# Will this change to a Trainium2 kernel pass its check?

The kernel runs 3 model parts in a row (sdxl, openelm, qwen317) on the 8 cores of one Trainium2 chip. It is written with Tile and Bass and kept as a source tree under src/, which a build step joins into one file. The check builds it, runs it in the instruction-level simulator with the race detector on, and compares the outputs with a reference. The source before the change passes.

## The change

~~~diff
--- a/src/common/arena.py
+++ b/src/common/arena.py
@@ -14,6 +14,18 @@
         self.bytes = -(-size // 32) * 32
     def meets(self, other):
         return self.first <= other.last and other.first <= self.last
+class Use:
+    def __init__(self, name, buffer, shape, first, last, at=0):
+        self.name, self.buffer, self.shape, self.first, self.last, self.at, self.size = name, buffer, shape, first, last, at, 1
+        for n in shape:
+            self.size *= n
+    def view(self, tile):
+        dims = "abcd"[: len(self.shape)]
+        sizes = dict(zip(dims, self.shape))
+        return tile[:, self.at : self.at + self.size].rearrange(f"p ({' '.join(dims)}) -> p {' '.join(dims)}", **sizes)
+    def meets(self, other):
+        apart = self.at >= other.at + other.size or other.at >= self.at + self.size
+        return self.buffer == other.buffer and not apart and self.first <= other.last and other.first <= self.last
 WEIGHTS = [(1, 1), (1, 0.5), (0.5, 0.5), (2, 1), (1, 2), (0, 1), (1, 0), (0.25, 0.5), (0.5, 1)]
 def pack(regions, capacity=SBUF_BYTES):
     for n, (a, b) in enumerate(WEIGHTS):
@@ -37,11 +49,14 @@
         placed.append(r)
     return {r.name: r for r in regions}
 class Arena:
-    def __init__(self, sbuf, psum, regions):
+    def __init__(self, sbuf, psum, regions, uses):
         self.sbuf, self.psum, self.regions, self.now, self.serial = sbuf, psum, pack(regions), 0, 0
-        self.banks, self.turn = {}, {}
+        self.banks, self.turn, self.uses = {}, {}, {u.name: u for u in uses}
+        for u in uses:
+            for other in uses:
+                assert u is other or not u.meets(other), f"{u.name} and {other.name} meet in {u.buffer}"
     def check(self, name):
-        r = self.regions[name]
+        r = self.uses[name] if name in self.uses else self.regions[name]
         assert r.first <= self.now <= r.last, f"{name} is planned for {ORDER[r.first]} to {ORDER[r.last]}, not {ORDER[self.now]}"
     def tile(self, name):
         r = self.regions[name]
--- a/src/common/core.py
+++ b/src/common/core.py
@@ -12,9 +12,15 @@
         self.tiles = {}
     def tile(self, name):
         self.arena.check(name)
+        use = self.arena.uses.get(name)
+        if use:
+            return use.view(self.tile(use.buffer))
         if name not in self.tiles:
             self.tiles[name] = self.arena.tile(name)
         return self.tiles[name]
+    def whole(self, name):
+        self.arena.check(name)
+        return self.tile(self.arena.uses[name].buffer if name in self.arena.uses else name)
     def bank(self, group, shape, dtype=F32):
         return self.arena.bank(group, shape, dtype)
     def find_index(self):
--- a/src/common/exchange.py
+++ b/src/common/exchange.py
@@ -2,12 +2,14 @@
 from concourse.replica_groups import get_cc_xor_peer_info
 from src.common.core import CORES
 GROUPS = [list(range(CORES))]
+PIECES = {"s_op_all": 2, "s_part_all1": 2, "s_part_all0": 2, "q_part_all": 2}
 class Exchange:
     def __init__(self, k):
         self.k, self.block, self.cc, self.sems, self.flying, self.sent, self.arrivals = k, None, None, {}, [], {}, []
-    def open(self, names, sends):
-        self.close()
-        tiles = [self.k.tile(n) for n in names if ":" not in n]
+    def open(self, sends):
+        uses = self.k.arena.uses.values()
+        names = [f"{u.name}:{n}" if n else u.name for u in uses for n in range(PIECES.get(u.name, 1))]
+        tiles = [self.k.tile(n) for n in dict.fromkeys(u.buffer for u in uses)]
         self.block = self.k.tc.collective(replica_groups=GROUPS, shared_outs=[t[:] for t in tiles], sems=len(names) + sends)
         self.cc = self.block.__enter__()
         self.sems, self.local = dict(zip(names, self.cc.sems)), list(self.cc.sems[len(names) :])
@@ -20,10 +22,9 @@
         waits, self.arrivals = self.arrivals, []
         return [self.sent.get(local, arrival) for local, arrival in waits], [arrival for _, arrival in waits]
     def close(self):
-        if self.block is not None:
-            self.settle()
-            self.block.__exit__(None, None, None)
-            self.block = None
+        self.settle()
+        assert not self.local, f"{len(self.local)} sends less than planned"
+        self.block.__exit__(None, None, None)
     def _broadcast(self, name, src, dst, critical, **form):
         dst, local = self.k.tile(name)[:] if dst is None else dst, self.local.pop()
         inc = self.cc.remote_dma_broadcast_einops(dst, src, remote_sem=self.sems[name], local_sem=local, **form)
--- a/src/openelm/attn.py
+++ b/src/openelm/attn.py
@@ -54,6 +54,5 @@
         hT = k.tile(f"o_h2T{half}")
         k.copy("va"[half], hT[:].rearrange("p (m j) q -> p m j q", m=3), src[:, :, :, half, :])
         k.exchange.gather(f"o_h2T_all{half}", hT[:].rearrange("p n q -> p (n q)"), "R p c -> S p R c", critical=half == 0)
-    k.exchange.settle()
     nc.scalar.copy(k.tile("o_x1")[:], out[:])
 
--- a/src/openelm/ffn.py
+++ b/src/openelm/ffn.py
@@ -12,7 +12,7 @@
     return first, ([part[:, j, :] for j in range(4)], lambda mt: hid[:, mt, :], down, 4, cfg.PIECE)
 def critical(k, half, banks):
     first, second = parts(k, half)
-    reads = [k.tile(n) for n in (f"o_h2T_all{half}", f"o_hid{half}", *(f"o_w{n}{j}" for n in ("gate", "up", "down") for j in range(2)))]
+    reads = [k.whole(n) for n in (f"o_h2T_all{half}", f"o_hid{half}", *(f"o_w{n}{j}" for n in ("gate", "up", "down") for j in range(2)))]
     pipeline.mlp(k, banks, reads, first[0], first[7], [(first, [(k.tile(f"o_part{half}"), second)])])
     send_parts(k, half)
 def background(k, half, banks):
--- a/src/openelm/plan.py
+++ b/src/openelm/plan.py
@@ -1,5 +1,5 @@
 from src.common.core import BF16, F32
-from src.sdxl.plan import region
+from src.sdxl.plan import region, use
 SMALL = [
     region("o_cs_in", [64], BF16, "start", "s_oproj"),
     region("o_cs32", [64], F32, "s_ckv", "s_oproj"),
@@ -16,7 +16,8 @@
     *[region(f"o_wq{n}", [2, 3, 768], BF16, "s_ln3", "o_qkv", "s_ffn1") for n in range(2)],
     region("o_wkv", [2, 4, 3, 192], BF16, "s_ln3", "o_qkv", "s_ffn1"),
     *[region(f"o_wo{n}", [2, 1536], BF16, ("s_ln3", "s_red1")[n // 2], "o_wo", ("s_ffn1", "s_red1")[n // 2]) for n in range(3)],
-    *[region(f"o_w{n}{c}", [2, 3, 448], BF16, "s_red1", "q_ffn", load) for n, load in (("gate", None), ("up", "o_attn")) for c in range(2)],
+    *[region(f"o_wgate{c}", [2, 3, 448], BF16, "s_red1", "q_ffn") for c in range(2)],
+    *[region(f"o_wup{c}", [2, 3, 448], BF16, "o_kv", "q_ffn", "o_attn") for c in range(2)],
     *[region(f"o_wdown{n}", [2, 1536], BF16, "o_in", "q_ffn", ("o_attn", "o_ffn0")[n]) for n in range(2)],
 ]
 WORK = [
@@ -30,7 +31,6 @@
     region("o_qkv", [5, 64], BF16, "o_qkv", "o_kv"),
     region("o_QT", [12, 32], BF16, "o_kv", "o_attn"),
     region("o_kvT", [128], BF16, "o_kv", "o_wo"),
-    region("o_kvT_all", [8, 96], BF16, "s_oproj", "o_attn"),
     region("o_V", [2, 3, 65], BF16, "o_in", "o_attn"),
     region("o_vT", [3, 256], BF16, "o_attn", "o_attn"),
     *[region(f"o_p{n}", [256], BF16, "o_attn", "o_attn") for n in range(3)],
@@ -41,16 +41,21 @@
     region("o_h2", [384], BF16, "o_wo", "o_wo"),
     *[region(f"o_h2T{half}", [12, 16], BF16, "o_wo", "o_red0") for half in range(2)],
     region("o_x1", [384], F32, "o_wo", "q_ffn"),
-    *[region(f"o_h2T_all{half}", [8, 192], BF16, "s_oproj", ("o_ffn0", "q_ffn")[half]) for half in range(2)],
     *[region(f"o_act{n}", [128], BF16, "o_ffn0", "q_ffn") for n in range(4)],
     region("o_hid0", [4, 128], BF16, "o_ffn0", "o_ffn0"),
     region("o_hid1", [4, 128], BF16, "o_ffn0", "q_ffn"),
     region("o_part0", [4, 384], BF16, "o_ffn0", "o_red0"),
     region("o_part1", [4, 384], BF16, "o_ffn0", "q_out"),
-    *[region(f"o_part_all{h}", [8, 384], BF16, "o_ffn0", "q_ffn") for h in range(2)],
     region("o_y0", [384], BF16, "o_red0", "q_out"),
     region("o_y1", [384], BF16, "q_ffn", "end"),
-    *[region(f"o_y_all{h}", [8, 384], BF16, "o_ffn0", "end") for h in range(2)],
 ]
 REGIONS = SMALL + WEIGHTS + WORK
+USES = [
+    use("o_kvT_all", "x_d", [8, 96], "s_red1", "o_attn"),
+    *[use(f"o_h2T_all{half}", "x_e", [8, 192], "s_red1", ("o_ffn0", "q_in")[half], 1536 * half) for half in range(2)],
+    use("o_part_all0", "x_a", [8, 384], "o_in", "o_red0"),
+    use("o_part_all1", "x_d", [8, 384], "o_wo", "q_ffn"),
+    use("o_y_all0", "x_b", [8, 384], "q_in", "end"),
+    use("o_y_all1", "x_e", [8, 384], "q_ffn", "end"),
+]
 
--- a/src/qwen317/ffn.py
+++ b/src/qwen317/ffn.py
@@ -10,7 +10,7 @@
     hT, hid = k.tile("q_hT_all"), k.tile("q_hid")
     rhs = lambda n: hT[:, :, 16 * n : 16 * n + 16]
     acts = [k.tile(f"q_act{n}") for n in range(6)]
-    reads = [hT, hid, *(k.tile(f"q_w{n}{j}") for n in ("gate", "up", "down") for j in range(6))]
+    reads = [k.whole("q_hT_all"), hid, *(k.tile(f"q_w{n}{j}") for n in ("gate", "up", "down") for j in range(6))]
     first = (hid, P, cfg.KT, rhs, lambda i, n, cols: weight(k, i, n, cols), cfg.MTS, ACT.Silu, acts)
     parts = []
     for n in range(2):
--- a/src/qwen317/plan.py
+++ b/src/qwen317/plan.py
@@ -1,5 +1,5 @@
 from src.common.core import BF16, F32
-from src.sdxl.plan import region
+from src.sdxl.plan import region, use
 START = {"gate": ["o_attn"] + ["o_ffn0"] * 5, "up": ["o_ffn0"] * 3 + ["q_in"] * 3}
 LOAD = {("gate", j): ["o_ffn0", "q_in", "q_ffn"][j // 2] for j in range(6)} | {("up", j): "q_ffn" for j in range(6)}
 REGIONS = [
@@ -11,13 +11,15 @@
     region("q_rms_sq", [384], BF16, "q_in", "q_in"),
     region("q_h", [384], BF16, "q_in", "q_in"),
     region("q_hT", [16, 16], BF16, "q_in", "q_ffn"),
-    region("q_hT_all", [8, 256], BF16, "o_ffn0", "q_ffn"),
     region("q_place", [4, 128], BF16, "s_ckv", "q_ffn"),
     *[region(f"q_act{n}", [128], BF16, "q_ffn", "q_ffn") for n in range(6)],
     region("q_hid", [6, 128], BF16, "q_ffn", "q_ffn"),
     *[region(f"q_part{n}", [2, 512], BF16, "q_ffn", "end") for n in range(2)],
-    region("q_part_all", [8, 256], BF16, "q_in", "q_out"),
     region("q_y", [256], BF16, "q_out", "end"),
-    region("q_y_all", [8, 256], BF16, "o_ffn0", "end"),
+]
+USES = [
+    use("q_hT_all", "x_c", [8, 256], "o_ffn0", "q_ffn"),
+    use("q_part_all", "x_a", [8, 256], "q_in", "q_out"),
+    use("q_y_all", "x_c", [8, 256], "q_out", "end"),
 ]
 
--- a/src/schedule.py
+++ b/src/schedule.py
@@ -18,7 +18,7 @@
 from src.qwen317 import plan as q_plan
 from src.sdxl import ckv, crossattn, ffn, ln1, load, oproj, qkv, selfattn
 from src.sdxl import config as cfg
-from src.sdxl.plan import REGIONS
+from src.sdxl.plan import REGIONS, USES
 LOADS = [
     "s_wk", "s_wv", "s_wq", "s_mem", "s_wckv", "s_wo",
     *[f"s_w{n}{j}{part}" for n in ("cq", "co") for part in range(2) for j in range(2)],
@@ -26,7 +26,6 @@
     "o_wq0", "o_wq1", "o_wkv", "o_wo0", "o_wo1", "o_wo2", *[f"o_w{n}{c}" for n in ("gate", "up", "down") for c in range(2)],
     *[f"q_wgate{j}" for j in range(6)], *[f"q_wup{j}" for j in range(6)], *[f"q_wdown{m}" for m in range(6)],
 ]
-LAST = ["o_y_all0", "o_y_all1", "q_y_all"]
 def at(k, stage):
     k.arena.now = AT[stage]
     k.stream.pump()
@@ -40,7 +39,7 @@
     consts.early(k, cfg.EPS)
     qkv.prepare(k)
     load.pad(k)
-    k.exchange.open(["s_kv_peer", "s_op_all", "s_op_all:1", "s_ckv_all"], sends=4)
+    k.exchange.open(sends=19)
     consts.moves(k)
     consts.sums(k)
     small = vectors.load(k) + load.own_rows(k)
@@ -67,8 +66,7 @@
     warm(k, 8)
     resume(k, "s_oproj")
     oproj.self_out(k, x1)
-    h3T, h2T = ["s_h3T_all10", "s_h3T_all11", "s_h3T_all0"], ["o_h2T_all0", "o_h2T_all1"]
-    k.exchange.open([*h3T, "s_part_all1", "s_part_all1:1", "o_kvT_all", *h2T, "s_y_all1", "s_part_all0", "s_part_all0:1"], sends=10)
+    k.exchange.settle()
     at(k, "s_cq")
     crossattn.queries(k)
     at(k, "s_cattn")
@@ -105,12 +103,13 @@
     at(k, "o_wo")
     o_attn.project(k)
     k.filler.drain()
+    k.nc.gpsimd.memset(k.tile("s_y_all0")[:, 0, 0:1], 0.0)
     ffn.send_parts(k, 0)
+    k.exchange.settle(2)
     warm(k, 14)
     resume(k, "o_ffn0")
-    k.exchange.open(["o_part_all0", "q_hT_all", "o_part_all1", "s_y_all0"], sends=3)
     o_ffn.critical(k, 0, "mm")
-    k.exchange.settle()
+    k.exchange.settle(3)
     k.stream.gate(k.exchange.gates())
     ffn.reduce(k, 0, ffn.begin(k, 0, "wide"))
     ffn.send_out(k, 0)
@@ -125,7 +124,6 @@
     k.stream.gate(k.exchange.gates())
     k.filler.drain()
     o_ffn.send_parts(k, 1)
-    k.exchange.open(["q_part_all", "q_part_all:1", *LAST], sends=2)
 def qwen(k):
     at(k, "q_ffn")
     k.arena.set_banks(tr=(0, 1), mm=(2, 3, 6, 7), bg=(4, 5), wide=(0, 1), warm=(4,))
@@ -147,7 +145,7 @@
 def run_all(tc, ins, outs):
     k = Core(tc, ins, outs)
     with tc.sbuf_pool(name="arena", bufs=1) as sbuf, tc.psum_pool(name="banks", bufs=1) as psum, tc.manual_schedule():
-        k.arena = Arena(sbuf, psum, REGIONS + o_plan.REGIONS + q_plan.REGIONS)
+        k.arena = Arena(sbuf, psum, REGIONS + o_plan.REGIONS + q_plan.REGIONS, USES + o_plan.USES + q_plan.USES)
         loads = {**load.weights(k), **o_load.weights(k), **q_load.weights(k)}
         k.stream = Stream(k, [(name, loads[name]) for name in LOADS])
         k.exchange, k.filler, k.sems = Exchange(k), Filler(), Sems(k)
--- a/src/sdxl/ffn.py
+++ b/src/sdxl/ffn.py
@@ -33,9 +33,9 @@
     rhs = lambda c, mt: k.tile(f"s_wdown{mt // 3}")[:, mt % 3, c * 320 : (c + 1) * 320]
     return [part[:, j, :] for j in range(4)], lhs, rhs, cfg.HT, cfg.QUARTER
 def critical(k, banks):
-    names = ["s_h3T_all10", "s_h3T_all11", "s_hid1", *(f"s_w{n}{j}" for n in ("gate", "up", "down") for j in range(2))]
+    names = ["s_h3T_all10", "s_hid1", *(f"s_w{n}{j}" for n in ("gate", "up", "down") for j in range(2))]
     steps = [(hidden(k, 1, half), [(k.tile(f"s_part1{half}"), down(k, 1, half))]) for half in range(2)]
-    pipeline.mlp(k, banks, [k.tile(n) for n in names], k.tile("s_hid1"), [k.tile(f"s_act{n}") for n in range(5)], steps)
+    pipeline.mlp(k, banks, [k.whole(n) for n in dict.fromkeys(names)], k.tile("s_hid1"), [k.tile(f"s_act{n}") for n in range(5)], steps)
     send_parts(k, 1)
     k.exchange.settle()
 def send_parts(k, par):
--- a/src/sdxl/plan.py
+++ b/src/sdxl/plan.py
@@ -1,8 +1,10 @@
-from src.common.arena import Region
+from src.common.arena import Region, Use
 from src.common.core import BF16, F32, P
 from src.common.stages import AT
 def region(name, shape, dtype, first, last, load=None):
     return Region(name, [P, *shape], dtype, AT[first], AT[last], load and AT[load])
+def use(name, buffer, shape, first, last, at=0):
+    return Use(name, buffer, shape, AT[first], AT[last], at)
 CONSTANTS = [
     region("ident", [128], BF16, "start", "end"),
     region("zeros", [512], BF16, "start", "end"),
@@ -45,7 +47,6 @@
     region("s_hT", [10, 256], BF16, "s_ln1", "s_qkv"),
     region("s_QT", [3, 256], BF16, "s_qkv", "s_attn"),
     region("s_kv", [1418], BF16, "start", "s_attn"),
-    region("s_kv_peer", [1418], BF16, "start", "s_attn"),
     *[region(f"s_P{n}", [512], BF16, "s_attn", "s_attn") for n in range(4)],
     *[region(f"s_PT{n}", [4, 128], BF16, "s_attn", "s_attn") for n in range(4)],
     region("s_nmax", [10], F32, "s_attn", "s_attn"),
@@ -53,11 +54,9 @@
     region("s_mix", [2, 320], BF16, "s_attn", "s_attn"),
     *[region(f"s_mixT{par}", [3, 128], BF16, "s_attn", "s_attn") for par in range(2)],
     *[region(f"s_op{par}", [4, 320], BF16, "s_attn", "s_oproj") for par in range(2)],
-    region("s_op_all", [8, 320], BF16, "start", "s_oproj"),
     region("s_own_rows", [2, 2, 128], BF16, "start", "s_oproj"),
     region("s_memT", [16, 128], BF16, "s_attn", "s_ckv"),
     region("s_ckv", [2, 160], BF16, "s_ckv", "s_cq"),
-    region("s_ckv_all", [8, 2, 160], BF16, "start", "s_cattn"),
     *[region(f"s_c{n}", [1280], BF16, "s_cq", "s_cq") for n in "kv"],
     region("s_kcT", [10, 128], BF16, "s_cq", "s_cattn"),
     region("s_Vc", [20, 65], BF16, "s_cq", "s_cattn"),
@@ -78,19 +77,25 @@
     region("s_ln3_small", [32], F32, "s_ln3", "s_ln3"),
     region("s_h3", [640], BF16, "s_ln3", "s_ln3"),
     *[region(f"s_h3T{n}", [10, 32 if n == "0" else 16], BF16, "s_ln3", "s_red1") for n in ("10", "11", "0")],
-    *[region(f"s_h3T_all1{half}", [8, 160], BF16, "s_oproj", "s_ffn1") for half in range(2)],
-    region("s_h3T_all0", [8, 320], BF16, "s_oproj", "o_wo"),
     *[region(f"s_act{n}", [256], BF16, "s_ffn1", "o_wo") for n in range(5)],
     region("s_hid1", [5, 256], BF16, "s_ffn1", "s_ffn1"),
     region("s_hid0", [5, 256], BF16, "s_red1", "o_wo"),
     *[region(f"s_part1{half}", [4, 320], BF16, "s_ffn1", "o_qkv") for half in range(2)],
-    region("s_part_all1", [8, 320], BF16, "s_oproj", "s_red1"),
     *[region(f"s_part0{half}", [4, 320], BF16, "s_red1", "q_in") for half in range(2)],
-    region("s_part_all0", [8, 320], BF16, "s_oproj", "o_red0"),
     region("s_y1", [320], BF16, "s_red1", "o_red0"),
-    region("s_y_all1", [8, 320], BF16, "s_oproj", "o_wo"),
     region("s_y0", [320], BF16, "o_ffn0", "q_ffn"),
-    region("s_y_all0", [8, 320], BF16, "o_ffn0", "end"),
 ]
-REGIONS = CONSTANTS + SMALL + WEIGHTS + WORK
+BUFFERS = [region(name, [n], BF16, "start", "end") for name, n in (("x_a", 3072), ("x_b", 3072), ("x_c", 2560), ("x_d", 3072), ("x_e", 3072), ("x_f", 2560))]
+REGIONS = CONSTANTS + SMALL + WEIGHTS + WORK + BUFFERS
+USES = [
+    use("s_kv_peer", "x_f", [1418], "start", "s_attn"),
+    use("s_op_all", "x_a", [8, 320], "start", "s_oproj"),
+    use("s_ckv_all", "x_b", [8, 2, 160], "start", "s_cattn"),
+    *[use(f"s_h3T_all1{half}", "x_d", [8, 160], "s_oproj", "s_ffn1", 1280 * half) for half in range(2)],
+    use("s_h3T_all0", "x_c", [8, 320], "s_oproj", "o_wo"),
+    use("s_part_all1", "x_a", [8, 320], "s_cq", "s_red1"),
+    use("s_part_all0", "x_b", [8, 320], "s_co", "o_red0"),
+    use("s_y_all1", "x_f", [8, 320], "s_oproj", "o_attn"),
+    use("s_y_all0", "x_f", [8, 320], "o_wo", "end"),
+]
 
~~~

## Review

The change replaces several collective blocks with one block over six shared buffers. The question for this look is how the exchange code opens blocks, sends, counts arrivals and settles before the change.

~~~text
$ cat -n src/common/exchange.py | sed -n '1,70p'
1	from concourse import mybir
2	from concourse.replica_groups import get_cc_xor_peer_info
3	from src.common.core import CORES
4	GROUPS = [list(range(CORES))]
5	class Exchange:
6	    def __init__(self, k):
7	        self.k, self.block, self.cc, self.sems, self.flying, self.sent, self.arrivals = k, None, None, {}, [], {}, []
8	    def open(self, names, sends):
9	        self.close()
10	        tiles = [self.k.tile(n) for n in names if ":" not in n]
11	        self.block = self.k.tc.collective(replica_groups=GROUPS, shared_outs=[t[:] for t in tiles], sems=len(names) + sends)
12	        self.cc = self.block.__enter__()
13	        self.sems, self.local = dict(zip(names, self.cc.sems)), list(self.cc.sems[len(names) :])
14	    def settle(self, count=None):
15	        now, self.flying = (self.flying, []) if count is None else (self.flying[:count], self.flying[count:])
16	        for name, local, inc, src in now:
17	            assert self.k.arena.regions[name].last >= self.k.arena.now, f"{name} is gone, its packets may not be"
18	            self.sent[local] = self.cc.wait_inc(local, inc, acquire_for_writing=[src], block_collective=True)
19	    def gates(self):
20	        waits, self.arrivals = self.arrivals, []
21	        return [self.sent.get(local, arrival) for local, arrival in waits], [arrival for _, arrival in waits]
22	    def close(self):
23	        if self.block is not None:
24	            self.settle()
25	            self.block.__exit__(None, None, None)
26	            self.block = None
27	    def _broadcast(self, name, src, dst, critical, **form):
28	        dst, local = self.k.tile(name)[:] if dst is None else dst, self.local.pop()
29	        inc = self.cc.remote_dma_broadcast_einops(dst, src, remote_sem=self.sems[name], local_sem=local, **form)
30	        self._announce(name, inc, local, self.k.nc.gpsimd.remote_dma_broadcast_local_sem_inc, src, dst, critical)
31	    def _announce(self, name, inc, local, local_inc, src, dst, critical=True):
32	        source = next(n for n, t in self.k.tiles.items() if t.tensor.name == src.tensor.name)
33	        self.flying.append((source, local, local_inc, src))
34	        arrival = self.cc.wait_inc(self.sems[name], inc, acquire=[dst])
35	        if critical:
36	            self.arrivals.append((local, arrival))
37	    def gather(self, name, src, pattern, dst=None, critical=True):
38	        self._broadcast(name, src, dst, critical, repeat=pattern)
39	    def scatter(self, name, src, pattern, dst=None, critical=True):
40	        self._broadcast(name, src, dst, critical, rearrange=pattern)
41	    def swap(self, name, src):
42	        dst, sem, local = self.k.tile(name)[:], self.sems[name], self.local.pop()
43	        for arm in self.k.tc.SwitchCoreId([mybir.EngineType.Pool], n=128):
44	            peer = get_cc_xor_peer_info(arm.logical, 1)
45	            engines = bin(peer.peer_dma_mask).count("1")
46	            self.cc.remote_dma(dst, src, remote_sem=sem, local_sem=local, pid=peer.peer_pid, routing_id=peer.peer_routing_id, dma_engine_mask=peer.peer_dma_mask)
47	        self._announce(name, engines, local, engines, src, dst)
48	    def to_first(self, name, src):
49	        dst, sem = self.k.tile(name)[0 : src.shape[0]], self.sems[name]
50	        for arm in self.k.tc.SwitchCoreId([mybir.EngineType.Pool], n=128):
51	            rank = arm.logical % CORES
52	            if rank:
53	                peer = get_cc_xor_peer_info(arm.logical, rank)
54	                self.cc.remote_dma(dst[:, rank, :], src, remote_sem=sem, pid=peer.peer_pid, routing_id=peer.peer_routing_id, dma_engine_mask=peer.peer_dma_mask)
55	            else:
56	                peers = [get_cc_xor_peer_info(arm.logical + r, r) for r in range(1, CORES)]
57	                self.k.nc.gpsimd.tensor_copy(dst[:, 0, :], src)
58	                self.cc.wait_inc(sem, sum(bin(p.peer_dma_mask).count("1") for p in peers), acquire=[dst])
~~~

Those lines showed open at line 8 closing the old block and creating a collective, settle at line 14 waiting on local semaphores, and to_first at line 48 using no local semaphore. The question for this look is in what order the first part of src/schedule.py opens blocks and gates before the change.

~~~text
$ cat -n src/schedule.py | sed -n '18,97p'
18	from src.qwen317 import plan as q_plan
19	from src.sdxl import ckv, crossattn, ffn, ln1, load, oproj, qkv, selfattn
20	from src.sdxl import config as cfg
21	from src.sdxl.plan import REGIONS
22	LOADS = [
23	    "s_wk", "s_wv", "s_wq", "s_mem", "s_wckv", "s_wo",
24	    *[f"s_w{n}{j}{part}" for n in ("cq", "co") for part in range(2) for j in range(2)],
25	    *[f"s_w{n}{j}" for n in ("gate", "up", "down") for j in range(2)],
26	    "o_wq0", "o_wq1", "o_wkv", "o_wo0", "o_wo1", "o_wo2", *[f"o_w{n}{c}" for n in ("gate", "up", "down") for c in range(2)],
27	    *[f"q_wgate{j}" for j in range(6)], *[f"q_wup{j}" for j in range(6)], *[f"q_wdown{m}" for m in range(6)],
28	]
29	LAST = ["o_y_all0", "o_y_all1", "q_y_all"]
30	def at(k, stage):
31	    k.arena.now = AT[stage]
32	    k.stream.pump()
33	def resume(k, stage):
34	    k.stream.gate(k.exchange.gates())
35	    at(k, stage)
36	def sdxl(k):
37	    load.columns(k)
38	    k.find_index()
39	    load.x_tiles(k)
40	    consts.early(k, cfg.EPS)
41	    qkv.prepare(k)
42	    load.pad(k)
43	    k.exchange.open(["s_kv_peer", "s_op_all", "s_op_all:1", "s_ckv_all"], sends=4)
44	    consts.moves(k)
45	    consts.sums(k)
46	    small = vectors.load(k) + load.own_rows(k)
47	    k.later = o_load.rope_inputs(k) + o_load.mask_inputs(k) + o_load.gains(k)
48	    k.nc.gpsimd.tensor_copy(k.tile("s_cols32")[:], k.tile("s_cols")[:])
49	    k.stream.pump(until="s_wq")
50	    k.stream.small = small
51	    k.arena.set_banks(tr=(0, 1, 6, 7), warm=(5,))
52	    at(k, "s_ln1")
53	    k.stream.flush()
54	    warm(k, 16)
55	    ln1.run(k)
56	    at(k, "s_qkv")
57	    k.arena.set_banks(tr=(0, 1), mm=(2, 3, 4, 5), acc=(6, 7), stat=(7,), row=(2, 3, 4, 5), wide_row=(2, 4), warm=(6,))
58	    qkv.run(k)
59	    at(k, "s_attn")
60	    selfattn.attend(k)
61	    k.arena.now = AT["s_ckv"]
62	    ckv.project(k)
63	    x1 = oproj.begin(k)
64	    o_load.rope(k)
65	    o_load.mask(k)
66	    q_inputs.place(k)
67	    warm(k, 8)
68	    resume(k, "s_oproj")
69	    oproj.self_out(k, x1)
70	    h3T, h2T = ["s_h3T_all10", "s_h3T_all11", "s_h3T_all0"], ["o_h2T_all0", "o_h2T_all1"]
71	    k.exchange.open([*h3T, "s_part_all1", "s_part_all1:1", "o_kvT_all", *h2T, "s_y_all1", "s_part_all0", "s_part_all0:1"], sends=10)
72	    at(k, "s_cq")
73	    crossattn.queries(k)
74	    at(k, "s_cattn")
75	    crossattn.attend(k)
76	    at(k, "s_co")
77	    oproj.cross_out(k)
78	    at(k, "s_ln3")
79	    ffn.norm_and_gather(k)
80	    resume(k, "s_ffn1")
81	    k.arena.set_banks(tr=(0, 1), mm=(4, 5, 2, 3), wide=(6,), stat=(7,), warm=(7,))
82	    y1 = ffn.begin(k, 1, "wide")
83	    warm(k, 12)
84	    ffn.critical(k, "mm")
85	    resume(k, "s_red1")
86	    k.arena.set_banks(tr=(0, 1), mm=(2, 3, 6), bg=(4, 5), wide=(6, 3), acc=(7,), stat=(7,), warm=(7,))
87	    k.filler.add(ffn.background(k, 0, "bg"))
88	    k.filler.take(4)
89	    warm(k, 2)
90	    ffn.reduce(k, 1, y1)
91	def openelm(k):
92	    k.arena.now = AT["o_in"]
93	    o_load.pad(k)
94	    k.stream.pump()
95	    k.nc.gpsimd.memset(k.tile("o_V")[:, :, :, 64:65], 1.0)
96	    o_inputs.run(k)
97	    at(k, "o_qkv")
~~~

The rest of src/schedule.py is needed beside its first part. The question for this look is which sends, settles and closes follow line 97 through the end of the run.

~~~text
$ cat -n src/schedule.py | sed -n '98,175p'
98	    o_qkv.run(k)
99	    at(k, "o_kv")
100	    o_qkv.share_kv(k)
101	    ffn.send_out(k, 1)
102	    resume(k, "o_attn")
103	    ffn.store(k, 1)
104	    o_attn.attend(k)
105	    at(k, "o_wo")
106	    o_attn.project(k)
107	    k.filler.drain()
108	    ffn.send_parts(k, 0)
109	    warm(k, 14)
110	    resume(k, "o_ffn0")
111	    k.exchange.open(["o_part_all0", "q_hT_all", "o_part_all1", "s_y_all0"], sends=3)
112	    o_ffn.critical(k, 0, "mm")
113	    k.exchange.settle()
114	    k.stream.gate(k.exchange.gates())
115	    ffn.reduce(k, 0, ffn.begin(k, 0, "wide"))
116	    ffn.send_out(k, 0)
117	    k.filler.add(o_ffn.background(k, 1, "bg"))
118	    k.filler.take(3)
119	    y1 = o_ffn.begin(k, 0, "wide")
120	    at(k, "o_red0")
121	    o_ffn.total(k, 0, y1)
122	    at(k, "q_in")
123	    q_inputs.run(k, y1)
124	    k.exchange.settle()
125	    k.stream.gate(k.exchange.gates())
126	    k.filler.drain()
127	    o_ffn.send_parts(k, 1)
128	    k.exchange.open(["q_part_all", "q_part_all:1", *LAST], sends=2)
129	def qwen(k):
130	    at(k, "q_ffn")
131	    k.arena.set_banks(tr=(0, 1), mm=(2, 3, 6, 7), bg=(4, 5), wide=(0, 1), warm=(4,))
132	    q_ffn.run(k)
133	    sent = k.exchange.cc.last_trigger
134	    k.exchange.to_first("o_y_all0", k.tile("o_y0")[0:64])
135	    y2 = q_ffn.begin(k)
136	    y1 = o_ffn.begin(k, 1, "bg")
137	    o_ffn.total(k, 1, y1)
138	    k.nc.vector.tensor_copy(k.tile("o_y1")[0:64], y1)
139	    warm(k, 12)
140	    k.exchange.to_first("o_y_all1", k.tile("o_y1")[0:64])
141	    ffn.store(k, 0, "sa", behind=sent)
142	    o_ffn.store(k, 0, "sa")
143	    o_ffn.store(k, 1, "a")
144	    at(k, "q_out")
145	    q_ffn.finish(k, y2)
146	    q_ffn.store(k)
147	def run_all(tc, ins, outs):
148	    k = Core(tc, ins, outs)
149	    with tc.sbuf_pool(name="arena", bufs=1) as sbuf, tc.psum_pool(name="banks", bufs=1) as psum, tc.manual_schedule():
150	        k.arena = Arena(sbuf, psum, REGIONS + o_plan.REGIONS + q_plan.REGIONS)
151	        loads = {**load.weights(k), **o_load.weights(k), **q_load.weights(k)}
152	        k.stream = Stream(k, [(name, loads[name]) for name in LOADS])
153	        k.exchange, k.filler, k.sems = Exchange(k), Filler(), Sems(k)
154	        sdxl(k)
155	        openelm(k)
156	        qwen(k)
157	        k.exchange.close()
~~~

The lines of src/schedule.py showed sends of 4, 10, 3 and 2 in four blocks, with settles at lines 113 and 124, and to_first in the qwen part. The question for this look is where each send, settle, gate, to_first, swap, gather and scatter stands in src/.

~~~text
$ grep -rnE 'exchange\.|send_parts|send_out|share_kv' src
src/sdxl/selfattn.py:50:    k.exchange.scatter(name, k.tile(f"s_op{par}")[:], "R (S q) j c -> S (j q) R c", dst=dst)
src/sdxl/selfattn.py:75:    k.exchange.settle()
src/sdxl/selfattn.py:83:    k.exchange.settle()
src/sdxl/ckv.py:18:    k.exchange.gather("s_ckv_all", own[:].rearrange("p t c -> p (t c)"), "R p c -> S p R c", dst=k.tile("s_ckv_all")[:].rearrange("p r t c -> p r (t c)"), critical=False)
src/sdxl/ffn.py:20:        k.exchange.gather(f"s_h3T_all{name}", own[:].rearrange("p k n -> p (k n)"), "R p c -> S p R c", critical=par == 1)
src/sdxl/ffn.py:21:    k.exchange.settle()
src/sdxl/ffn.py:39:    send_parts(k, 1)
src/sdxl/ffn.py:40:    k.exchange.settle()
src/sdxl/ffn.py:41:def send_parts(k, par):
src/sdxl/ffn.py:44:        k.exchange.scatter(name, k.tile(f"s_part{par}{half}")[:], "R (S q) j c -> S (j q) R c", dst=dst, critical=par == 1)
src/sdxl/ffn.py:56:def send_out(k, par):
src/sdxl/ffn.py:57:    k.exchange.to_first(f"s_y_all{par}", k.tile(f"s_y{par}")[:])
src/sdxl/qkv.py:27:    k.exchange.swap("s_kv_peer", kv[:])
src/sdxl/qkv.py:28:    k.exchange.arrivals.clear()
src/qwen317/inputs.py:34:    k.exchange.gather("q_hT_all", hT[:].rearrange("p n q -> p (n q)"), "R p c -> S p R c")
src/qwen317/ffn.py:24:        k.exchange.scatter(name, src, "R (S q) j c -> S (j q) R c", dst=k.tile("q_part_all")[64 * n : 64 * n + 64, :, :])
src/qwen317/ffn.py:33:    k.exchange.to_first("q_y_all", y[:])
src/schedule.py:34:    k.stream.gate(k.exchange.gates())
src/schedule.py:43:    k.exchange.open(["s_kv_peer", "s_op_all", "s_op_all:1", "s_ckv_all"], sends=4)
src/schedule.py:71:    k.exchange.open([*h3T, "s_part_all1", "s_part_all1:1", "o_kvT_all", *h2T, "s_y_all1", "s_part_all0", "s_part_all0:1"], sends=10)
src/schedule.py:100:    o_qkv.share_kv(k)
src/schedule.py:101:    ffn.send_out(k, 1)
src/schedule.py:108:    ffn.send_parts(k, 0)
src/schedule.py:111:    k.exchange.open(["o_part_all0", "q_hT_all", "o_part_all1", "s_y_all0"], sends=3)
src/schedule.py:113:    k.exchange.settle()
src/schedule.py:114:    k.stream.gate(k.exchange.gates())
src/schedule.py:116:    ffn.send_out(k, 0)
src/schedule.py:124:    k.exchange.settle()
src/schedule.py:125:    k.stream.gate(k.exchange.gates())
src/schedule.py:127:    o_ffn.send_parts(k, 1)
src/schedule.py:128:    k.exchange.open(["q_part_all", "q_part_all:1", *LAST], sends=2)
src/schedule.py:133:    sent = k.exchange.cc.last_trigger
src/schedule.py:134:    k.exchange.to_first("o_y_all0", k.tile("o_y0")[0:64])
src/schedule.py:140:    k.exchange.to_first("o_y_all1", k.tile("o_y1")[0:64])
src/schedule.py:157:        k.exchange.close()
src/openelm/attn.py:51:    k.exchange.settle()
src/openelm/attn.py:56:        k.exchange.gather(f"o_h2T_all{half}", hT[:].rearrange("p n q -> p (n q)"), "R p c -> S p R c", critical=half == 0)
src/openelm/attn.py:57:    k.exchange.settle()
src/openelm/ffn.py:17:    send_parts(k, half)
src/openelm/ffn.py:22:def send_parts(k, half):
(43 lines in all)
~~~

Hazards: remote overwrite in x_a to x_f, x_f under the store and its narrow memset, sources under settle(2) and settle(3), slot count, packing. What do sends, reduce and store in src/sdxl/ffn.py do?

~~~text
$ cat -n src/sdxl/ffn.py | sed -n '1,75p'
1	from src.common import mlp, pipeline
2	from src.common.core import ACT, P
3	from src.common.linear import chain
4	from src.common.norms import layer_norm_pair
5	from src.common.order import warm
6	from src.common.rows import halves, strides, turned
7	from src.common.vectors import bias_row, column
8	from src.sdxl import config as cfg
9	def norm_and_gather(k):
10	    x2, h3 = k.tile("s_x2"), k.tile("s_h3")
11	    layer_norm_pair(k, halves(h3), halves(x2), cfg.EPS, "s_ln3", lambda: warm(k, 3), lambda: warm(k, 6))
12	    turn = turned(k, strides(h3, 5))[:].rearrange("p m (j h r q) -> p (m j) h r q", j=2, h=2, r=2)
13	    tmp = k.tile("s_ln3_t")
14	    view = lambda ap: ap.rearrange("p k (h q) -> p k h q", q=16)
15	    for name, halves_of in (("10", slice(0, 1)), ("11", slice(1, 2)), ("0", slice(0, 2))):
16	        own, par, n = k.tile(f"s_h3T{name}"), int(name[0]), 16 * (halves_of.stop - halves_of.start)
17	        gain, bias = (column(k, f"sdxl_{v}_m", "vectors5").unsqueeze(2).to_broadcast([P, 10, n]) for v in "gb")
18	        k.nc.vector.tensor_mul(view(tmp[:, :, 0:n]), turn[:, :, halves_of, par, :], view(gain))
19	        k.nc.vector.tensor_add(own[:], tmp[:, :, 0:n], bias)
20	        k.exchange.gather(f"s_h3T_all{name}", own[:].rearrange("p k n -> p (k n)"), "R p c -> S p R c", critical=par == 1)
21	    k.exchange.settle()
22	def hidden(k, par, half=None):
23	    hT = k.tile("s_h3T_all0" if half is None else f"s_h3T_all1{half}")
24	    lo, tokens = (0, 256) if half is None else (128 * half, 128)
25	    own = lambda t: t[..., lo : lo + tokens]
26	    rhs = lambda n: hT[:, :, 16 * n : 16 * n + 16] if half is not None else hT[:, :, n * 32 : (n + 1) * 32].rearrange("p r (h q) -> p h r q", h=2)
27	    weight = lambda i, n, cols: k.tile(f"s_w{('gate', 'up')[i]}{n % 2}")[:, n // 2, cols]
28	    acts, bias = [own(k.tile(f"s_act{n}")) for n in range(5)], tuple(column(k, f"sdxl_b_{n}") for n in ("gate", "up"))
29	    return k.tile(f"s_hid{par}")[:, :, lo : lo + tokens], tokens, cfg.KT, rhs, weight, range(0, cfg.HID, P), ACT.Gelu_apprx_tanh, acts, bias
30	def down(k, par, half):
31	    hid, part = k.tile(f"s_hid{par}"), k.tile(f"s_part{par}{half}")
32	    lhs = lambda mt: hid[:, mt, half * P : (half + 1) * P]
33	    rhs = lambda c, mt: k.tile(f"s_wdown{mt // 3}")[:, mt % 3, c * 320 : (c + 1) * 320]
34	    return [part[:, j, :] for j in range(4)], lhs, rhs, cfg.HT, cfg.QUARTER
35	def critical(k, banks):
36	    names = ["s_h3T_all10", "s_h3T_all11", "s_hid1", *(f"s_w{n}{j}" for n in ("gate", "up", "down") for j in range(2))]
37	    steps = [(hidden(k, 1, half), [(k.tile(f"s_part1{half}"), down(k, 1, half))]) for half in range(2)]
38	    pipeline.mlp(k, banks, [k.tile(n) for n in names], k.tile("s_hid1"), [k.tile(f"s_act{n}") for n in range(5)], steps)
39	    send_parts(k, 1)
40	    k.exchange.settle()
41	def send_parts(k, par):
42	    for half, name in enumerate((f"s_part_all{par}", f"s_part_all{par}:1")):
43	        dst = k.tile(f"s_part_all{par}")[64 * half : 64 * half + 64, :, :]
44	        k.exchange.scatter(name, k.tile(f"s_part{par}{half}")[:], "R (S q) j c -> S (j q) R c", dst=dst, critical=par == 1)
45	def begin(k, par, group):
46	    ps, x2, row = k.bank(group, [P, cfg.QUARTER]), k.tile("s_x2"), bias_row(k, "sdxl_b_down")
47	    for jj in range(2):
48	        k.nc.tensor.matmul(ps[:], k.spread[:, 2 * par + jj, :], x2[:, jj * 320 : (jj + 1) * 320], start=jj == 0, stop=False)
49	    for j4 in range(4):
50	        k.nc.tensor.matmul(ps[32 * j4 : 32 * j4 + 32, :], k.ones[0:1, 0:32], row[:, j4 * 320 : (j4 + 1) * 320], start=False, stop=False)
51	    return ps
52	def reduce(k, par, ps):
53	    got, y = k.tile(f"s_part_all{par}"), k.tile(f"s_y{par}")
54	    chain(k.nc, ps[:], ((k.by_piece[:], got[:, r, :]) for r in range(8)), first=False)
55	    k.nc.vector.tensor_copy(y[:], ps[:])
56	def send_out(k, par):
57	    k.exchange.to_first(f"s_y_all{par}", k.tile(f"s_y{par}")[:])
58	def store(k, par, engines="s", behind=None):
59	    every = k.tile(f"s_y_all{par}")
60	    rows = k.outs[0].rearrange("(h s q r) n -> r h q s n", h=2, s=8, r=2)
61	    for j4 in range(4):
62	        for half in range(2):
63	            at = 32 * j4 + 16 * half
64	            k.store(rows[par, half, :, :, j4 * 320 : (j4 + 1) * 320], every[at : at + 16, :, :], engines[half % len(engines)], behind)
65	def background(k, par, banks):
66	    yield from mlp.hidden(k, banks, *hidden(k, par))
67	    for half in range(2):
68	        yield from mlp.down(k, banks, *down(k, par, half))
~~~

Lines 61 to 64 of src/sdxl/ffn.py showed eight stores of 16 partitions each over all ranks, and line 54 a PE chain reading every rank. The sends read their sources from regions, and the settles were moved in the change. The question for this look is what lines 35 to 60 of src/openelm/attn.py send and settle.

~~~text
$ cat -n src/openelm/attn.py | sed -n '1,60p'
1	from src.common.core import ACT, ALU, BF16, P, X
2	from src.common.norms import rms_split
3	from src.common.rows import strides, turned
4	from src.openelm import config as cfg
5	from src.openelm.inputs import rows
6	from src.openelm.qkv import turn_values
7	def attend(k):
8	    nc, QT, kvT, V, mask = k.nc, k.tile("o_QT"), k.tile("o_kvT_all"), k.tile("o_V"), k.tile("o_mask")
9	    small, pT, mix = k.tile("o_small"), k.tile("o_pT"), k.tile("o_mix")
10	    banks = [k.bank("mm", [P, 256]) for _ in range(3)]
11	    for u in range(3):
12	        nc.tensor.matmul(banks[u][:], k.ident[:], mask[:], start=True, stop=False)
13	    for u in range(3):
14	        q = QT[:64, 4 * u : 4 * u + 4, :].rearrange("e h n -> e (h n)")
15	        nc.tensor.matmul(banks[u][:], q, kvT[:64, :, 32 * u : 32 * u + 32], start=False, stop=True)
16	    vT, got = k.tile("o_vT"), kvT[64:128, :, :].rearrange("p r (u n) -> p r u n", u=3)
17	    nc.gpsimd.tensor_copy(vT[64:128, :, :].rearrange("p u (r n) -> p r u n", n=32), got)
18	    for u in range(3):
19	        nc.vector.tensor_reduce(out=small[:, u : u + 1], in_=banks[u][:], axis=X, op=ALU.max, negate=True)
20	        nc.scalar.activation(k.tile(f"o_p{u}")[:], banks[u][:], ACT.Exp, bias=small[:, u : u + 1], scale=1.0)
21	    turn_values(k)
22	    k.filler.take(1)
23	    outs = k.bank("acc", [P, 3, 65])
24	    for u in range(3):
25	        tr = k.bank("tr", [P, 2, P], BF16)
26	        for kt in range(2):
27	            nc.tensor.transpose(tr[:, kt, :], k.tile(f"o_p{u}")[:, kt * P : (kt + 1) * P], k.ident[:])
28	        k.copy("vav"[u], pT[:, 2 * u : 2 * u + 2, :], tr[:])
29	    for u in range(3):
30	        for kt in range(2):
31	            nc.tensor.matmul(outs[:, u, :], pT[:, 2 * u + kt, :], V[:, kt, u, :], start=kt == 0, stop=kt == 1)
32	    nc.vector.reciprocal(small[:, 4:7], outs[:, :, 64])
33	    nc.vector.tensor_mul(mix[:], outs[:, :, 0:64], small[:, 4:7].unsqueeze(2).to_broadcast([P, 3, 64]))
34	    k.filler.take(1)
35	def project(k):
36	    nc, mix, mT = k.nc, k.tile("o_mix"), k.tile("o_mixT")
37	    out = k.bank("wide", [P, cfg.PIECE])
38	    rows(k, out, False)
39	    ps = k.bank("tr", [P, 3, P], BF16)
40	    for u in range(3):
41	        nc.tensor.transpose(ps[:64, u, :], mix[:, u, :], k.ident[:])
42	    src = ps[:64, :, :].rearrange("p u (t s n) -> p (u t) s n", s=2, n=32)
43	    nc.vector.tensor_copy(mT[0:64, :, :], src[:, :, 0, :])
44	    nc.scalar.copy(mT[64:128, :, :], src[:, :, 1, :])
45	    for t in range(6):
46	        for j in range(4):
47	            rhs = k.tile(f"o_wo{t // 2}")[:, t % 2, cfg.PIECE * j : cfg.PIECE * (j + 1)]
48	            nc.tensor.matmul(out[32 * j : 32 * j + 32, :], mT[:, t, :], rhs, start=False, stop=t == 5)
49	    h2 = k.tile("o_h2")
50	    rms_split(k, h2[:], out[:], cfg.EPS, cfg.WIDTH, [(k.sums[32], slice(0, cfg.PIECE))], "o_rms2", k.tile("o_row_g_m")[:], meanwhile=lambda: k.filler.take(1))
51	    k.exchange.settle()
52	    src = turned(k, strides(h2, 3))[:].rearrange("p m (j h q) -> p m j h q", j=4, h=2)
53	    for half in range(2):
54	        hT = k.tile(f"o_h2T{half}")
55	        k.copy("va"[half], hT[:].rearrange("p (m j) q -> p m j q", m=3), src[:, :, :, half, :])
56	        k.exchange.gather(f"o_h2T_all{half}", hT[:].rearrange("p n q -> p (n q)"), "R p c -> S p R c", critical=half == 0)
57	    k.exchange.settle()
58	    nc.scalar.copy(k.tile("o_x1")[:], out[:])
~~~

The openelm part and its reads of x_a, x_d and x_e decide several reuses. The question for this look is which engines read o_h2T_all and o_part_all in src/openelm/ffn.py, and where its sends stand.

~~~text
$ cat -n src/openelm/ffn.py | sed -n '1,55p'
1	from src.common import mlp, pipeline
2	from src.common.core import ACT, P
3	from src.common.linear import chain
4	from src.openelm import config as cfg
5	def parts(k, half):
6	    hT, hid, part = k.tile(f"o_h2T_all{half}"), k.tile(f"o_hid{half}"), k.tile(f"o_part{half}")
7	    rhs = lambda n: hT[:, :, 16 * n : 16 * n + 16]
8	    weight = lambda i, n, cols: k.tile(f"o_w{('gate', 'up')[i]}{n % 4 // 2}")[:, n % 2, n // 4, cols]
9	    down = lambda c, mt: k.tile(f"o_wdown{mt // 2}")[:, mt % 2, cfg.PIECE * c : cfg.PIECE * (c + 1)]
10	    acts = [k.tile(f"o_act{n}") for n in range(4)]
11	    first = (hid, P, cfg.KT, rhs, weight, cfg.MTS, ACT.Silu, acts)
12	    return first, ([part[:, j, :] for j in range(4)], lambda mt: hid[:, mt, :], down, 4, cfg.PIECE)
13	def critical(k, half, banks):
14	    first, second = parts(k, half)
15	    reads = [k.tile(n) for n in (f"o_h2T_all{half}", f"o_hid{half}", *(f"o_w{n}{j}" for n in ("gate", "up", "down") for j in range(2)))]
16	    pipeline.mlp(k, banks, reads, first[0], first[7], [(first, [(k.tile(f"o_part{half}"), second)])])
17	    send_parts(k, half)
18	def background(k, half, banks):
19	    first, second = parts(k, half)
20	    yield from mlp.hidden(k, banks, *first)
21	    yield from mlp.down(k, banks, *second)
22	def send_parts(k, half):
23	    part = k.tile(f"o_part{half}")
24	    k.exchange.scatter(f"o_part_all{half}", part[:], "R (S q) j c -> S (j q) R c", dst=k.tile(f"o_part_all{half}")[0:64, :, :], critical=half == 0)
25	def begin(k, half, group):
26	    ps = k.bank(group, [P, cfg.PIECE])[0:64]
27	    k.nc.tensor.matmul(ps, k.tile("o_pick")[:, half, :], k.tile("o_x1")[:], start=True, stop=False)
28	    return ps
29	def total(k, half, ps):
30	    got = k.tile(f"o_part_all{half}")
31	    chain(k.nc, ps, ((k.ident[0:64, 0:64], got[0:64, r, :]) for r in range(8)), first=False)
32	def store(k, half, engines="s", behind=None):
33	    every, rows = k.tile(f"o_y_all{half}"), k.outs[1].rearrange("(h s q) n -> h q s n", h=2, s=8)
34	    for j in range(4):
35	        k.store(rows[half, :, :, j * cfg.PIECE : (j + 1) * cfg.PIECE], every[16 * j : 16 * j + 16, :, :], engines[j % len(engines)], behind)
~~~

The last reuse of x_a and x_c happens in the qwen part. The question for this look is which lines of src/qwen317/ffn.py read q_hT_all and q_part_all, and where the final send and store stand.

~~~text
$ cat -n src/qwen317/ffn.py | sed -n '1,50p'
1	from src.common import pipeline
2	from src.common.core import ACT, P
3	from src.common.linear import chain
4	from src.qwen317 import config as cfg
5	from src.qwen317.inputs import residual
6	def weight(k, which, n, cols):
7	    j, m = (n % 4, n // 4) if n < 12 else (4, n - 12) if n < 15 else (5, 0)
8	    return k.tile(f"q_w{('gate', 'up')[which]}{j}")[:, m, cols]
9	def run(k):
10	    hT, hid = k.tile("q_hT_all"), k.tile("q_hid")
11	    rhs = lambda n: hT[:, :, 16 * n : 16 * n + 16]
12	    acts = [k.tile(f"q_act{n}") for n in range(6)]
13	    reads = [hT, hid, *(k.tile(f"q_w{n}{j}") for n in ("gate", "up", "down") for j in range(6))]
14	    first = (hid, P, cfg.KT, rhs, lambda i, n, cols: weight(k, i, n, cols), cfg.MTS, ACT.Silu, acts)
15	    parts = []
16	    for n in range(2):
17	        part = k.tile(f"q_part{n}")
18	        down = lambda c, mt, n=n: k.tile(f"q_wdown{mt}")[:, 1024 * n + 512 * c : 1024 * n + 512 * c + 512]
19	        parts.append((part, ([part[:, c, :] for c in range(2)], lambda mt: hid[:, mt, :], down, len(cfg.MTS), 512)))
20	    turns = [[0, 4, 8], [1, 5, 9], [2, 6, 10], [3, 7, 11], [12, 13, 14, 15]]
21	    pipeline.mlp(k, "mm", reads, hid, acts, [(first, parts)], together=2, turns=turns)
22	    for n, name in enumerate(("q_part_all", "q_part_all:1")):
23	        src = k.tile(f"q_part{n}")[:].rearrange("p c n -> p (c n)").rearrange("p (j n) -> p j n", n=cfg.PIECE)
24	        k.exchange.scatter(name, src, "R (S q) j c -> S (j q) R c", dst=k.tile("q_part_all")[64 * n : 64 * n + 64, :, :])
25	def begin(k):
26	    ps = k.bank("wide", [P, cfg.PIECE])
27	    residual(k, ps)
28	    return ps
29	def finish(k, ps):
30	    nc, got, y = k.nc, k.tile("q_part_all"), k.tile("q_y")
31	    chain(nc, ps[:], ((k.ident[:], got[:, r, :]) for r in range(8)), first=False)
32	    nc.vector.tensor_copy(y[:], ps[:])
33	    k.exchange.to_first("q_y_all", y[:])
34	def store(k):
35	    every, rows = k.tile("q_y_all"), k.outs[2].rearrange("(s q) n -> q s n", s=8)
36	    for j in range(8):
37	        k.store(rows[:, :, j * cfg.PIECE : (j + 1) * cfg.PIECE], every[16 * j : 16 * j + 16, :, :], "sa"[j % 2])
~~~

The tile lookup and the store helper belong to src/common/core.py, which the change edits. The question for this look is whether stores run on one core or on all, and how Core.tile names and caches tiles.

~~~text
$ cat -n src/common/core.py | sed -n '1,75p'
1	from concourse import mybir
2	from src.common.order import after
3	BF16, F32 = mybir.dt.bfloat16, mybir.dt.float32
4	ACT = mybir.ActivationFunctionType
5	ALU = mybir.AluOpType
6	X = mybir.AxisListType.X
7	P = 128
8	CORES = 8
9	class Core:
10	    def __init__(self, tc, ins, outs):
11	        self.tc, self.nc, self.ins, self.outs = tc, tc.nc, ins, outs
12	        self.tiles = {}
13	    def tile(self, name):
14	        self.arena.check(name)
15	        if name not in self.tiles:
16	            self.tiles[name] = self.arena.tile(name)
17	        return self.tiles[name]
18	    def bank(self, group, shape, dtype=F32):
19	        return self.arena.bank(group, shape, dtype)
20	    def find_index(self):
21	        self.pid, self.pool_pid, self.act_pid = (e.partition_id() for e in (self.nc.sync, self.nc.gpsimd, self.nc.scalar))
22	    def store(self, out, in_, engine="s", behind=None):
23	        queue, pid = {"s": (self.nc.sync, self.pid), "a": (self.nc.scalar, self.act_pid)}[engine]
24	        made = queue.dma_start(out=out, in_=in_, cond=pid == 0)
25	        if behind is not None:
26	            after(self.tc, made.ins, behind.ins, "stores must not hold up an exchange")
27	    def copy(self, engine, out, in_):
28	        return (self.nc.scalar.copy if engine == "a" else self.nc.vector.tensor_copy)(out, in_)
~~~

Lines 22 to 25 of src/common/core.py showed that only core 0 executes a store. The send of q_hT_all and its place on the engines decide the reuse of x_a and x_c. The question for this look is which engines produce q_hT in src/qwen317/inputs.py after o_ffn.total.

~~~text
$ cat -n src/qwen317/inputs.py | sed -n '1,45p'
1	from src.common.core import P
2	from src.common.norms import rms_split
3	from src.common.rows import strides, turned
4	from src.common.vectors import column
5	from src.qwen317 import config as cfg
6	def moves():
7	    out, at = {}, 0
8	    while at < 2048:
9	        src = at % 1536
10	        n = min(256 - at % 256, 384 - src % 384)
11	        out.setdefault((at % 256, src % 384, n), []).append((at // 256, src // 384))
12	        at += n
13	    return sorted(out.items())
14	def place(k):
15	    k.nc.gpsimd.memset(k.tile("q_place")[:], 0.0)
16	    for n, (_, blocks) in enumerate(moves()):
17	        for to, frm in blocks:
18	            k.nc.gpsimd.tensor_copy(k.tile("q_place")[0:64, n, 16 * to : 16 * to + 16], k.ident[0:64, 16 * frm : 16 * frm + 16])
19	def residual(k, ps):
20	    y = k.tile("o_y0")[0:64]
21	    for n, ((to, frm, count), _) in enumerate(moves()):
22	        assert n or (to, count) == (0, cfg.PIECE)
23	        k.nc.tensor.matmul(ps[:, to : to + count], k.tile("q_place")[0:64, n, :], y[:, frm : frm + count], start=n == 0, stop=False)
24	def run(k, total):
25	    nc, y, h, w = k.nc, k.tile("o_y0")[0:64], k.tile("q_h")[0:64], k.tile("q_weigh")[0:64]
26	    parts = [(w[:, 0, :], slice(0, 128)), (w[:, 1, :], slice(128, 384))]
27	    rms_split(k, h, total, cfg.EPS, cfg.WIDTH, parts, "q_rms", copy=y, meanwhile=lambda: k.filler.take(1))
28	    hT, ps, gain = k.tile("q_hT"), turned(k, [*strides(h, 3), h[:, 0:P]]), column(k, "qwen317_g_m", "vectors3").rearrange("p (m j) -> p m j", j=5)
29	    src = ps[:].rearrange("p m (j n) -> p m j n", j=4)
30	    out = hT[:, 0:12, :].rearrange("p (m j) q -> p m j q", m=3)
31	    nc.vector.tensor_mul(out, src[:, 0:3], gain[:, :, 0:4].unsqueeze(3).to_broadcast([P, 3, 4, 16]))
32	    nc.vector.tensor_mul(hT[:, 12:15, :], src[:, 0:3, 0, :], gain[:, :, 4:5].to_broadcast([P, 3, 16]))
33	    nc.vector.tensor_scalar_mul(hT[:, 15, :], src[:, 3, 1, :], column(k, "qwen317_g_m"))
34	    k.exchange.gather("q_hT_all", hT[:].rearrange("p n q -> p (n q)"), "R p c -> S p R c")
~~~

The lines showed rms_split, PE turns and vector writes before the send of q_hT_all. o_kvT_all now overwrites bytes of s_h3T_all10 in x_d. The question for this look is which engines build o_kvT before share_kv sends it, so that the order behind the PE chain of reduce is known.

~~~text
$ cat -n src/openelm/qkv.py | sed -n '1,60p'
1	from src.common.core import ACT, ALU, BF16, P, X
2	from src.openelm import config as cfg
3	def run(k):
4	    nc, hT, wkv = k.nc, k.tile("o_h1T"), k.tile("o_wkv")
5	    ps = k.bank("wide", [P, 320])
6	    for n in range(cfg.KT):
7	        (m, j), lhs = divmod(n, 4), hT[:, n // 4, n % 4 * 32 : n % 4 * 32 + 32]
8	        last = n == cfg.KT - 1
9	        for u in range(4):
10	            nc.tensor.matmul(ps[32 * u : 32 * u + 32, 0:192], lhs, k.tile(f"o_wq{j // 2}")[:, j % 2, m, 192 * u : 192 * u + 192], start=n == 0, stop=False)
11	        for u in range(4):
12	            v = min(u, 2)
13	            nc.tensor.matmul(ps[32 * u : 32 * u + 32, 192:320], lhs, wkv[:, :, j, m, 64 * v : 64 * v + 64], start=False, stop=last)
14	    k.tiles["o_qkv_ps"] = ps
15	    nc.scalar.activation(k.tile("o_sq")[:, 3, :], ps[:, 192:256], ACT.Square, accum_out=k.tile("o_qk_small")[:, 3:4])
16	    nc.scalar.copy(k.tile("o_qkv")[:, 4, :], ps[:, 256:320])
17	    rotate(k, ps, slice(3, 4))
18	    k.filler.take(1)
19	def rotate(k, ps, heads):
20	    nc, s, n = k.nc, k.tile("o_qk_small"), heads.stop - heads.start
21	    qk = ps[:, 64 * heads.start : 64 * heads.stop].rearrange("p (h e) -> p h e", e=64)
22	    xr, t1, t2, out = (k.tile(f"o_{name}")[:, heads, :] for name in ("xr", "t1", "t2", "qkv"))
23	    cos, sin = (k.tile("o_rope")[:, i, heads, :] for i in range(2))
24	    var, rstd = s[:, 4 + heads.start : 4 + heads.stop], s[:, 8 + heads.start : 8 + heads.stop]
25	    nc.vector.tensor_scalar(out=var, in0=s[:, heads], scalar1=1.0 / cfg.DIM, scalar2=cfg.EPS, op0=ALU.mult, op1=ALU.add)
26	    nc.gpsimd.tensor_tensor(out=rstd, in0=var, in1=k.minus_half[:].to_broadcast([P, n]), op=ALU.pow)
27	    nc.vector.tensor_mul(t1, qk, cos)
28	    nc.vector.tensor_mul(t2[:, :, 0:32], qk[:, :, 32:64], sin[:, :, 0:32])
29	    nc.vector.tensor_mul(t2[:, :, 32:64], qk[:, :, 0:32], sin[:, :, 32:64])
30	    nc.vector.tensor_add(xr, t1, t2)
31	    nc.vector.tensor_mul(out, xr, rstd.unsqueeze(2).to_broadcast([P, n, 64]))
32	def share_kv(k):
33	    nc, qkv, kvT = k.nc, k.tile("o_qkv"), k.tile("o_kvT")
34	    pk = k.bank("tr", [P, P], BF16)
35	    nc.tensor.transpose(pk[:], qkv[:, 3:5, :].rearrange("p a e -> p (a e)"), k.ident[:])
36	    nc.vector.tensor_copy(kvT[:], pk[:])
37	    k.exchange.gather("o_kvT_all", kvT[:, 0:96], "R p c -> S p R c")
38	    ps, sq = k.tiles["o_qkv_ps"], k.tile("o_sq")
39	    nc.scalar.activation(sq[:, 0:3, :], ps[:, 0:192].rearrange("p (h e) -> p h e", e=64), ACT.Square)
40	    nc.scalar.activation(k.tile("o_small")[:, 7:8], k.minus_half[:], ACT.Exp)
41	    nc.vector.tensor_reduce(out=k.tile("o_qk_small")[:, 0:3], in_=sq[:, 0:3, :], axis=X, op=ALU.add)
42	    rotate(k, ps, slice(0, 3))
43	    k.filler.take(2)
44	    pq = k.bank("tr", [P, 3, P], BF16)
45	    for h in range(3):
46	        nc.tensor.transpose(pq[:64, h, :], qkv[:, h, :], k.ident[:])
47	    QT = k.tile("o_QT")
48	    nc.scalar.copy(QT[:64, :, :].rearrange("e (u h) n -> e h u n", h=3), pq[:64, :, :].rearrange("e h (u n) -> e h u n", u=4))
49	    k.filler.take(3)
50	def turn_values(k):
51	    nc, vT, V = k.nc, k.tile("o_vT"), k.tile("o_V")
52	    pv = k.bank("tr", [P, 2, 3, 64], BF16)
53	    for kt in range(2):
54	        for u in range(3):
55	            nc.tensor.transpose(pv[:, kt, u, :], vT[64:128, u, kt * P : (kt + 1) * P], k.ident[64:128, 64:128])
56	    nc.scalar.copy(V[:, :, :, 0:64], pv[:])
~~~

share_kv transposes on PE at line 35, after the reduce. 24 names plus 19 sends in one block stay open, as does the packing of regions. The question for the check is whether these two open points, or anything unseen, refuse the kernel.

## Verdict

1. The change puts arrivals in x_a to x_f under one collective.
2. x_d: o_kvT_all replaces s_h3T_all1. The sender's PE transpose for kvT (openelm/qkv.py 35) comes after its PE chain over s_part_all1 (sdxl/ffn.py 54), which needs parts sent after the peers' reads. o_part_all1 needs the peers' h2T, sent after attention.
3. x_a, x_e, x_c: each later send needs parts, h3T, h2T or hT from the peers, produced after their reads, by data or PE order. x_b: s_part_all0 needs h3T; o_y_all0 follows the q_part sends on Pool.
4. x_f weighs most: s_y_all0 could overwrite s_y_all1 under core 0's DMA stores. The eight stores (sdxl/ffn.py 61-64) cover 128 partitions including rank 0; the new memset touches column 0 of all, so Pool waits for them before send_parts(0). Peers' y0 needs those parts.
5. settle(2) takes both h2T sends, settle(3) both s_part0 and o_part0; o_part1 and q_part settle at close, inside their regions. 4+10+3+2=19 sends match.
6. Each name has its own slot, so counts do not mix.
7. Open: room for 24+19 slots, the packing, and view slicing on the shared tiles were not proved; likely they fit.

Forecast: passes.

## The check

~~~text
tile_stack_sdxl_openelm_qwen317.py: 37 modules, 1650 lines
Relative error of output 0 in the simulator: 5.028e-03
Relative error of output 1 in the simulator: 6.243e-03
Relative error of output 2 in the simulator: 7.350e-03
1 passed
~~~

## What the pass rests on

The check passed with all three outputs within 7.350e-03, so the open points of slot cap and packing did not fire. Of the reuses, x_f is the one guarded by an added instruction, the memset in openelm of src/schedule.py. The question for this run is whether the race detector objects once that memset alone is gone.

On core 0 the eight DMA stores of ffn.store(k, 1) read s_y_all1 in x_f, and the peers later write s_y_all0 into the same bytes. The memset of column 0 conflicts with every one of those stores, so Pool waits for them before ffn.send_parts(k, 0), whose parts the peers need before s_y0 exists. Without it, core 0 likely sends its parts while the stores are not known to be done, and the peers' writes are unordered with the reads of the stores.

~~~diff
--- a/src/schedule.py
+++ b/src/schedule.py
@@ -103,7 +103,6 @@
     at(k, "o_wo")
     o_attn.project(k)
     k.filler.drain()
-    k.nc.gpsimd.memset(k.tile("s_y_all0")[:, 0, 0:1], 0.0)
     ffn.send_parts(k, 0)
     k.exchange.settle(2)
     warm(k, 14)
~~~

The build should succeed and the run likely ends with the race detector's RaceCondition on core 0: a peer's remote write of s_y_all0 into x_f against a DMA store's read of s_y_all1.

~~~text
tile_stack_sdxl_openelm_qwen317.py: 37 modules, 1649 lines
E   concourse.bass_interp.WorkerRaceCondition: Worker process crashed during simulation: 1 (exit code 1)
E   Worker 1 raised bass_rust.RaceCondition: Multi-core race on x_f_140: prior op issued by core 0, current op issued by core 2 (detected on core 0)
E   WRITE(x_f_140) without proper synchronization with prior op READ(x_f_140) that updates DMAHW1_88 to 48, but this WRITE only waited on DMAHW1_88 >= 32. The prior op is SDMA packets on HWDGE queue of SP (qSPDynamicHW) engines 0,1,2,3,4,5,6,7,8,9,10,11,12,13,14,15 (#69 on engine 0).
E   Prior Instruction I-2250 :  SP DMACopy wait:S[Pool_88]>=40 out=[dt.bfloat16@out_0_set:R[SP_tmp_7746][[2560, 16], [40960, 8], [1, 320]], R64[SP_bcreg1_lo:SP_bcreg1_hi]] in=[dt.bfloat16@x_f_140_set:[[2560, 16], [320, 8], [1, 320]], R64[SP_bcreg1_lo:SP_bcreg1_hi]] queue=qSPDynamicHW mode=Copy oob_is_err=False cce_op=AluOpType.bypass single_packet=False ant_dge_precooked=True  update:S[DMAHW1_88]+=16 layer=timed_kernel
E   Current Instruction I-2656 :  PL RemoteDMAHostgenTriggerAnt wait:S[monotonic_255]>=R[Pool_monotonic_255_cnt] out=[dt.bfloat16@x_f_140_set+640:[[2560, 128], [1, 320]]] in=[dt.bfloat16@s_y0_2638_set:[[320, 128], [1, 320]]] local_sem_update=SyncUpdate(sync_type='semaphore', id=177, ant_name='DMAHOSTGEN2_88', update_mode='sem-add-imm', update_value=16, update_reg=None) dma_engine_masks=[65535] alu_ops=[0] n_srcs=[1] n_dsts=[1] dst_core_ids=[4] dst_routing_ids=[0] dst_write_sems=[124] dst_write_sem_names=['collective_12_88'] src_core_ids=[256] src_read_sems=[256] src_read_sem_names=['']  layer=timed_kernel
E   Prior READ AP: PhysicalAccessPattern(ap=[[2560, 16], [320, 8], [1, 320]], offset=0, dtype=dt.bfloat16, dynamic_ap_info=None, memref='x_f_140', memsetref='x_f_140_set', shape_register=None, bass_ap=None)
E   Current WRITE AP: PhysicalAccessPattern(ap=[[2560, 128], [1, 320]], offset=640, dtype=dt.bfloat16, dynamic_ap_info=None, memref='x_f_140', memsetref='x_f_140_set', shape_register=None, bass_ap=None)
E   Shadow view of prior READ:1582
E   Shadow view of current WRITE:1404
E   Prior Instruction Traceback:
E     File "test_sim_stack_sdxl_openelm_qwen317.py", line 1161, in test_tile_stack_sdxl_openelm_qwen317
E       _rtest()
E     File "test_sim_stack_sdxl_openelm_qwen317.py", line 867, in test_tile_stack_sdxl_openelm_qwen317
E       _ret = tile_stack_sdxl_openelm_qwen317_kernel(tc, ins, outs)
E     File "src/main.py:8, in tile_stack_sdxl_openelm_qwen317_kernel
E       schedule__run_all(tc, ins, outs)
E     File "src/schedule.py:152, in schedule__run_all
E       schedule__openelm(k)
E     File "src/schedule.py:101, in schedule__openelm
E       sdxl_ffn__store(k, 1)
E     File "src/sdxl/ffn.py:64, in sdxl_ffn__store
E       k.store(rows[par, half, :, :, j4 * 320 : (j4 + 1) * 320], every[at : at + 16, :, :], engines[half % len(engines)], behind)
E     File "src/common/core.py:30, in store
E       made = queue.dma_start(out=out, in_=in_, cond=pid == 0)
E   Current Instruction Traceback:
E     File "test_sim_stack_sdxl_openelm_qwen317.py", line 1161, in test_tile_stack_sdxl_openelm_qwen317
E       _rtest()
E     File "test_sim_stack_sdxl_openelm_qwen317.py", line 867, in test_tile_stack_sdxl_openelm_qwen317
E       _ret = tile_stack_sdxl_openelm_qwen317_kernel(tc, ins, outs)
E     File "src/main.py:8, in tile_stack_sdxl_openelm_qwen317_kernel
E       schedule__run_all(tc, ins, outs)
E     File "src/schedule.py:152, in schedule__run_all
E       schedule__openelm(k)
E     File "src/schedule.py:114, in schedule__openelm
E       sdxl_ffn__send_out(k, 0)
E     File "src/sdxl/ffn.py:57, in sdxl_ffn__send_out
E       k.exchange.to_first(f"s_y_all{par}", k.tile(f"s_y{par}")[:])
E     File "src/common/exchange.py:55, in to_first
E       self.cc.remote_dma(dst[:, rank, :], src, remote_sem=sem, pid=peer.peer_pid, routing_id=peer.peer_routing_id, dma_engine_mask=peer.peer_dma_mask)
E     File "concourse/tile.py", line 1128, in remote_dma
1 failed
~~~

## Why

On core 0, eight SP stores of s_y_all1 (src/sdxl/ffn.py, lines 61 to 64) read bytes of x_f that s_y_all0 later overwrites. The added memset overlaps the reads of all eight and stands before ffn.send_parts(k, 0); those parts feed reduce, which makes the peers' s_y0 (lines 52 to 57). The changed kernel passed. With only the memset removed, the race detector raised RaceCondition on x_f: core 2's send of s_y0 had waited only for DMAHW1_88 >= 32, while the store's read updates it to 48. The runs do not isolate what orders the other reuses, nor the new settle counts.

In these runs, s_y_all1 followed by s_y_all0 in x_f held with the memset and raced without it; the source before the change opened a new collective between their sends.

Read before the verdict: src/common/exchange.py:1-70, src/schedule.py:18-97, src/schedule.py:98-175, src/sdxl/ffn.py:1-75, src/openelm/attn.py:1-60, src/openelm/ffn.py:1-55, src/qwen317/ffn.py:1-50, src/common/core.py:1-75, src/qwen317/inputs.py:1-45, src/openelm/qkv.py:1-60.
